# Will this change to a Trainium2 kernel pass its check?

The kernel runs 3 model parts in a row (w2v, aftf, olmo1) on the 8 cores of one Trainium2 chip. It is written with Tile and Bass and kept as a source tree under src/, which a build step joins into one file. The check builds it, runs it in the instruction-level simulator with the race detector on, and compares the outputs with a reference. The source before the change passes.

## The change

~~~diff
--- a/src/aftf/groups.py
+++ b/src/aftf/groups.py
@@ -1,7 +1,7 @@
 from types import SimpleNamespace
 from src.aftf.config import BA, BM, BUP, EPS, GA, GM, MINE
 ENTER = SimpleNamespace(T=MINE, at=0, z="zg2", h="x1_s", vec="vec2", gain=GA, bias=BA, banks=(4, 5))
-PROJECT = SimpleNamespace(T=MINE, mix="mix2_d", w=("wo2a", "wo2b"), bias_row=None, halves=(0, 2), xb="xC", x="xC", z="zg2", scratch="stg2", row=1, eps=EPS, after="bd2")
+PROJECT = SimpleNamespace(T=MINE, mix="mix2_d", w=("wo2a", "wo2b"), bias_row=None, sums=(0, 1), turned=(2, 3), turn="turnC", xb="xC", x="xC", z="zg2", scratch="stg2", row=1, eps=EPS, after="bd2")
 def stripe(h):
     return SimpleNamespace(
         T=32, at=32 * h, z="zg2", h=f"h2_s{h}", vec="vec2", gain=GM, bias=BM, banks=((4, 5), (0, 2))[h], hd=f"h2_d{h}", wup="wup2", hid=f"hid2_{h}", bup=BUP,
--- a/src/aftf/plan.py
+++ b/src/aftf/plan.py
@@ -20,6 +20,7 @@
     "rden": (114 * KB, (128, 512), F32, 10, 10),
     "mix2_s": (119 * KB, (128, 8, 64), BF16, 10, 12),
     "mix2_d": (120 * KB, (128, 8, 64), BF16, 10, 12),
+    "turnC": (115 * KB, (128, 2, 256), BF16, 12, 12),
     "xC": (110 * KB, (64, 1024), F32, 8, 15),
     "zg2": (205 * KB, (64, 1024), BF16, 8, 15),
     **{f"h2_s{h}": (124 * KB + 512 + 512 * h, (128, 8, 32), BF16, 12, 14) for h in range(2)},
--- a/src/common/project.py
+++ b/src/common/project.py
@@ -1,31 +1,37 @@
 from src.common import norms
 from src.common.section import section
 from src.common.types import ACTF, ALU
-def matmuls(K, p, loads=()):
-    nc, a, T = K.nc, K.A, p.T
-    mix, ws = a[p.mix], [a[n] for n in p.w]
+def run(K, p, loads=()):
+    nc, a, T, ident = K.nc, K.A, p.T, K.A["ident"]
+    mix, ws, turn, x, xb, sc = a[p.mix], [a[n] for n in p.w], a[p.turn], a[p.x], a[p.xb], a[p.scratch][0 : p.T, p.row, :]
     with section(K, "project_" + p.x) as s:
-        for half, bank in enumerate(p.halves):
-            ps, cols = a.bank(bank)[0:T, :], slice(512 * half, 512 * half + 512)
-            if p.bias_row:
-                nc.tensor.matmul(ps, lhsT=a["ones"][0:1, 0:T], rhs=a[p.bias_row][0:1, cols], start=True, stop=False)
-                s.last(s.pe, a["ones"], a[p.bias_row])
-            for r in range(8):
-                mm = nc.tensor.matmul(ps, lhsT=mix[:, r, :], rhs=ws[r * len(ws) // 8][:, r % (8 // len(ws)), cols], start=r == 0 and not p.bias_row, stop=r == 7)
-                if half == r == 0:
-                    K.stream.put(K, s, loads, s.pe.tick(mm))
-            s.free(s.pe.tick(mm), a.pair[bank // 2])
-        s.last(s.pe, mix, *ws)
-def statistics(K, p):
-    nc, a, T = K.nc, K.A, p.T
-    x, xb, sc = a[p.x], a[p.xb], a[p.scratch][0:T, p.row, :]
-    with section(K, "stats_" + p.x) as s:
-        for half, bank in enumerate(p.halves):
-            ps, cols = a.bank(bank), slice(512 * half, 512 * half + 512)
-            s.dve.wait(s.dve.tick(nc.vector.tensor_tensor(out=x[:, cols], in0=xb[:, cols], in1=ps[0:T, :], op=ALU.add)))
-            s.last(s.dve, a.pair[bank // 2])
+        copied = []
+        for half, (clock, copy) in enumerate(((s.dve, nc.vector.tensor_copy), (s.act, nc.scalar.copy))):
+            ps = a.bank(p.sums[half])[:, 0 : 4 * T]
+            for j in range(4):
+                out, cols = ps[:, T * j : T * j + T], slice(512 * half + 128 * j, 512 * half + 128 * j + 128)
+                if p.bias_row:
+                    nc.tensor.matmul(out, lhsT=a[p.bias_row][0:1, cols], rhs=a["ones"][0:1, 0:T], start=True, stop=False)
+                    s.last(s.pe, a["ones"], a[p.bias_row])
+                for r in range(8):
+                    w = ws[r * len(ws) // 8][:, r % (8 // len(ws)), cols]
+                    mm = nc.tensor.matmul(out, lhsT=w, rhs=mix[:, r, :], start=r == 0 and not p.bias_row, stop=r == 7)
+                    if half == j == r == 0:
+                        K.stream.put(K, s, loads, s.pe.tick(mm))
+            clock.wait(s.pe.tick(mm))
+            copied.append(clock.tick(copy(turn[:, half, :], ps)))
+            s.last(clock, turn, a.pair[p.sums[half] // 2])
+        for half in range(2):
+            ps, cols = a.half(p.turned[half])[0:T, 0:512], slice(512 * half, 512 * half + 512)
+            s.pe.wait(copied[half])
+            for j in range(4):
+                mm = nc.tensor.transpose(ps[:, 128 * j : 128 * j + 128], turn[:, half, T * j : T * j + T], ident[:, :])
+            s.dve.wait(s.pe.tick(mm))
+            s.dve.wait(s.dve.tick(nc.vector.tensor_tensor(out=x[:, cols], in0=xb[:, cols], in1=ps, op=ALU.add)))
+            s.last(s.dve, a.pair[p.turned[half] // 2])
             ready = s.dve.tick(nc.vector.bn_stats(out=sc[:, 2 + 6 * half : 8 + 6 * half], in_=x[:, cols]))
         norms.rstd(s, nc, sc, p.eps, a["power"][0:T, 0:1], norms.mean_var(s, nc, sc, ready))
+        s.last(s.pe, mix, turn, ident, *ws)
         s.last(s.dve, x, xb)
         s.last(s.pool, a["power"], a[p.scratch])
 def norm(K, p):
--- a/src/schedule.py
+++ b/src/schedule.py
@@ -39,8 +39,7 @@
         attend.steps(K, both, 12, rest, head=lambda s: w2v_enter.tiles(K, s))
         scatter(K, "mixA_d", "mixA_s")
         attend.steps(K, both, 3, rest, kept=attend.FLIPS, loads={0: olmo1_load.gate_up(K, "up_l0", "up_h0", "up_l1")})
-        project.matmuls(K, A)
-        project.statistics(K, A)
+        project.run(K, A)
         aftf_load.columns(K)
         project.norm(K, A)
         project.columns(K, A)
@@ -65,9 +64,8 @@
         project.columns(K, aftf_groups.ENTER)
         x1 = gather(K, "x1_d", "x1_s", later=True)
         enter.residual(K, a["yA"])
-        project.matmuls(K, B)
+        project.run(K, B)
         near.weigh(K)
-        project.statistics(K, B)
         near.flip(K)
         project.norm(K, B)
         project.columns(K, B)
@@ -79,8 +77,7 @@
         olmo1_fold.run(K, "gate", 0)
         tables.load(K, ACTF.Gelu_apprx_tanh)
         mlp.run(K, B, (0, 1), loads=aftf_load.late(K, 1))
-        project.matmuls(K, P, aftf_load.up(K) + aftf_load.down(K))
-        project.statistics(K, P)
+        project.run(K, P, aftf_load.up(K) + aftf_load.down(K))
         project.norm(K, P)
         mlp.run(K, B, (2,))
         for p in (C, D):
--- a/src/w2v/groups.py
+++ b/src/w2v/groups.py
@@ -4,7 +4,7 @@
 def names(g, banks):
     n = g.name
     return SimpleNamespace(
-        T=g.mine, mix=f"mix{n}_d", w=("wo1",), bias_row="bo1", halves=((0, 2), (6, 7))["AB".index(n)], xb=f"x{n}b", x="x" + n, z="zg", h=f"h{n}_s", scratch="stg1", row="AB".index(n), vec="vec1", gain=GM, bias=BM, eps=EPS,
+        T=g.mine, mix=f"mix{n}_d", w=("wo1",), bias_row="bo1", sums=((0, 1), (6, 7))["AB".index(n)], turned=((2, 3), (0, 1))["AB".index(n)], turn="turn" + n, xb=f"x{n}b", x="x" + n, z="zg", h=f"h{n}_s", scratch="stg1", row="AB".index(n), vec="vec1", gain=GM, bias=BM, eps=EPS,
         after="bd1", banks=banks, hd=f"h{n}_d", wup="wup1", hid="hid" + n, bup=BUP, wdn="wdn1", ps=f"p{n}_s", pd=f"p{n}_d", y="y" + n, at=0,
     )
 GROUP = {"A": names(A, (5, 7)), "B": names(B, (4, 5))}
--- a/src/w2v/plan.py
+++ b/src/w2v/plan.py
@@ -44,6 +44,8 @@
     **{f"pB_d{h}": (143 * KB + 6144 * h, (128, 8, 384), BF16, 11, 13) for h in range(2)},
     "yA": (193 * KB, (64, 1024), BF16, 8, 10),
     "yB": (195 * KB, (96, 1024), BF16, 13, 14),
+    "turnA": (112 * KB, (128, 2, 256), BF16, 4, 7),
+    "turnB": (119 * KB, (128, 2, 384), BF16, 8, 9),
     "rows0": (22 * KB, (1, 2304), BF16, 0, 0),
     "rows1": (27 * KB, (1, 2688), BF16, 0, 1),
     "vec0": (198 * KB + 576, (128, 18), F32, 0, 2),
~~~

## Review

The diff places a new tile turnC at 115 KB in src/aftf/plan.py, for phase 12. Which tiles share those bytes, and in which phases do they live?

~~~text
$ cat -n src/aftf/plan.py | sed -n '1,60p'
1	from src.common.types import BF16, F32
2	KB = 1024
3	PLAN = {
4	    "pos": (42 * KB, (128, 4, 512), BF16, 2, 9),
5	    "nearT": (156 * KB + 256, (128, 1280), BF16, 8, 10),
6	    "wq2": (22 * KB, (128, 8, 128), BF16, 6, 10),
7	    "wk2": (24 * KB, (128, 8, 128), BF16, 6, 10),
8	    "wv2": (20 * KB, (128, 8, 128), BF16, 6, 10),
9	    "wup2": (26 * KB, (128, 8, 512), BF16, 12, 14),
10	    "wdn2": (34 * KB, (128, 4, 1024), BF16, 12, 14),
11	    "wo2a": (165 * KB, (128, 4, 1024), BF16, 8, 12),
12	    "wo2b": (173 * KB, (128, 4, 1024), BF16, 9, 12),
13	    "x1_s": (123 * KB + 512, (128, 8, 64), BF16, 8, 10),
14	    "x1_d": (135 * KB, (128, 8, 512), BF16, 7, 10),
15	    "heT": (62 * KB, (128, 512), BF16, 10, 10),
16	    "hvT": (63 * KB, (128, 512), BF16, 10, 10),
17	    "sig": (64 * KB, (128, 512), BF16, 10, 10),
18	    "heN": (65 * KB, (128, 4, 128), BF16, 10, 10),
19	    "hvN": (66 * KB, (128, 4, 128), BF16, 10, 10),
20	    "rden": (114 * KB, (128, 512), F32, 10, 10),
21	    "mix2_s": (119 * KB, (128, 8, 64), BF16, 10, 12),
22	    "mix2_d": (120 * KB, (128, 8, 64), BF16, 10, 12),
23	    "xC": (110 * KB, (64, 1024), F32, 8, 15),
24	    "zg2": (205 * KB, (64, 1024), BF16, 8, 15),
25	    **{f"h2_s{h}": (124 * KB + 512 + 512 * h, (128, 8, 32), BF16, 12, 14) for h in range(2)},
26	    **{f"h2_d{h}": ((127 + 4 * h) * KB, (128, 8, 256), BF16, 10, 14) for h in range(2)},
27	    **{f"hid2_{h}": ((155 + 2 * h) * KB, (128, 4, 256), BF16, 14, 14) for h in range(2)},
28	    **{f"p2_{h}_s{j}": ((165 + 8 * h + 2 * j) * KB, (128, 8, 128), BF16, 14, 15) for h in range(2) for j in range(2)},
29	    **{f"p2_{h}_d{j}": ((169 + 8 * h + 2 * j) * KB, (128, 8, 128), BF16, 13, 15) for h in range(2) for j in range(2)},
30	    "y2": (42 * KB, (64, 1024), BF16, 15, 17),
31	    "bo2": (199 * KB, (64, 1024), BF16, 2, 8),
32	    "bd2": (201 * KB, (64, 1024), BF16, 2, 15),
33	    "vec2": (197 * KB + 160, (128, 40), F32, 0, 15),
34	    "rows20": (159 * KB, (1, 2432), BF16, 0, 5),
35	    "rows21": (165 * KB, (1, 2560), BF16, 0, 5),
36	    "stg2": (197 * KB + 512, (128, 3, 16), F32, 4, 15),
37	    "negmax": (198 * KB + 512, (128, 8), F32, 0, 10),
38	    "bkrow": (198 * KB + 128, (1, 128), BF16, 0, 10),
39	}
~~~

In src/aftf/plan.py turnC takes (2 x 256 x 2 bytes) 1 KB from 115 KB; xC ends at 114 KB, rden lives in 10 and mix2_s starts at 119 KB, so no overlap within this file. The diff also puts turnA at 112 KB (4 to 7) and turnB at 119 KB (8 to 9) in src/w2v/plan.py. Which tiles there share 112 to 122 KB, and when?

~~~text
$ cat -n src/w2v/plan.py | sed -n '1,75p'
1	from src.common.types import BF16, F32
2	KB = 1024
3	PLAN = {
4	    **{f"xt{t}": ((46 + 2 * t) * KB, (128, 1024), BF16, 0, 0) for t in range(5)},
5	    "xe1": (56 * KB, (80, 1024), BF16, 0, 0),
6	    "sq": (147 * KB + 512, (128, 4, 1024), BF16, 0, 0),
7	    "h0_s": (58 * KB, (128, 8, 80), BF16, 0, 1),
8	    "h0_0": (0, (128, 8, 640), BF16, 0, 2),
9	    "h0_1": (10 * KB, (128, 8, 640), BF16, 0, 2),
10	    "wq1": (121 * KB, (128, 8, 128), BF16, 0, 2),
11	    "wk1": (123 * KB, (128, 8, 128), BF16, 0, 2),
12	    "wv1": (125 * KB, (128, 8, 128), BF16, 0, 2),
13	    "vT": (190 * KB, (128, 640), BF16, 1, 2),
14	    "qA": (135 * KB, (128, 512), BF16, 0, 6),
15	    "qB": (136 * KB, (128, 768), BF16, 0, 6),
16	    "kT0": (137 * KB + 512, (128, 1280), BF16, 0, 6),
17	    "kT1": (156 * KB + 256, (128, 1280), BF16, 0, 7),
18	    "v": (140 * KB, (128, 10, 128), BF16, 0, 6),
19	    "p0": (142 * KB + 512, (128, 640), BF16, 2, 6),
20	    "p1": (142 * KB + 1792, (128, 640), BF16, 2, 6),
21	    "p2": (142 * KB + 3072, (128, 640), BF16, 2, 6),
22	    "p3": (142 * KB + 4352, (128, 640), BF16, 2, 6),
23	    **{f"pT{i}": ((181 * KB, 147 * KB + 512)[i // 2] + 4480 * (i % 2), (128, 5, 448), BF16, 2, 6) for i in range(4)},
24	    "wo1": (70 * KB, (128, 8, 1024), BF16, 0, 7),
25	    "wup1": (86 * KB, (128, 8, 512), BF16, 0, 9),
26	    "wdn1": (94 * KB, (128, 4, 1024), BF16, 0, 11),
27	    "xA": (102 * KB, (64, 1024), F32, 0, 8),
28	    "xB": (106 * KB, (96, 1024), F32, 0, 13),
29	    "xAb": (110 * KB, (64, 1024), BF16, 0, 5),
30	    "xBb": (195 * KB, (96, 1024), BF16, 0, 9),
31	    "mixA_s": (114 * KB, (128, 8, 64), BF16, 2, 4),
32	    "mixA_d": (115 * KB, (128, 8, 64), BF16, 0, 4),
33	    "mixB_s": (116 * KB, (128, 8, 96), BF16, 3, 7),
34	    "mixB_d": (117 * KB + 512, (128, 8, 96), BF16, 0, 7),
35	    "hA_s": (121 * KB, (128, 8, 64), BF16, 4, 6),
36	    "hB_s": (122 * KB, (128, 8, 96), BF16, 7, 9),
37	    "hA_d": (127 * KB, (128, 8, 512), BF16, 0, 6),
38	    "hB_d": (143 * KB, (128, 8, 768), BF16, 7, 9),
39	    "hidA": (159 * KB, (128, 4, 512), BF16, 6, 6),
40	    "hidB": (159 * KB, (128, 4, 768), BF16, 9, 11),
41	    **{f"pA_s{h}": (165 * KB + 4096 * h, (128, 8, 256), BF16, 6, 7) for h in range(2)},
42	    **{f"pA_d{h}": (173 * KB + 4096 * h, (128, 8, 256), BF16, 0, 8) for h in range(2)},
43	    **{f"pB_s{h}": (181 * KB + 6144 * h, (128, 8, 384), BF16, 12, 13) for h in range(2)},
44	    **{f"pB_d{h}": (143 * KB + 6144 * h, (128, 8, 384), BF16, 11, 13) for h in range(2)},
45	    "yA": (193 * KB, (64, 1024), BF16, 8, 10),
46	    "yB": (195 * KB, (96, 1024), BF16, 13, 14),
47	    "rows0": (22 * KB, (1, 2304), BF16, 0, 0),
48	    "rows1": (27 * KB, (1, 2688), BF16, 0, 1),
49	    "vec0": (198 * KB + 576, (128, 18), F32, 0, 2),
50	    "vec1": (197 * KB, (128, 40), F32, 0, 13),
51	    "bo1": (66 * KB, (1, 1024), BF16, 0, 7),
52	    "bd1": (68 * KB, (96, 1024), BF16, 0, 13),
53	    "st1": (62 * KB + 512, (128, 6, 16), F32, 0, 1),
54	    "stg1": (197 * KB + 768, (128, 2, 16), F32, 4, 13),
55	    "att1": (63 * KB, (128, 22, 4), F32, 2, 6),
56	    "zg": (64 * KB, (96, 1024), BF16, 4, 7),
57	}
~~~

The hunks of src/schedule.py replace matmuls and statistics by run in three places. What stands around the old matmuls and statistics for group B?

~~~text
$ cat -n src/schedule.py | sed -n '1,80p'
1	from src.aftf import enter, mix, near
2	from src.aftf import groups as aftf_groups
3	from src.aftf import load as aftf_load
4	from src.aftf import plan as aftf_plan
5	from src.common import arena, consts, exchange, finish, mlp, project, stores, tables, warm
6	from src.common.context import Kernel
7	from src.common.types import ACTF
8	from src.olmo1 import down, gateup
9	from src.olmo1 import enter as olmo1_enter
10	from src.olmo1 import fold as olmo1_fold
11	from src.olmo1 import load as olmo1_load
12	from src.olmo1 import plan as olmo1_plan
13	from src.w2v import attend, load, qkv
14	from src.w2v import enter as w2v_enter
15	from src.w2v import config as w2v
16	from src.w2v import plan as w2v_plan
17	from src.w2v.groups import GROUP
18	PLAN = {**consts.PLAN, **w2v_plan.PLAN, **aftf_plan.PLAN, **olmo1_plan.PLAN}
19	def run(tc, ins, outs):
20	    nc = tc.nc
21	    with nc.sbuf_tensor("arena", [128, arena.SIZE // 4], arena.F32) as slab:
22	        K = Kernel(tc, ins, outs, arena.Arena(nc, slab, PLAN))
23	        with tc.manual_schedule():
24	            stages(K)
25	def stages(K):
26	    a, load_ = K.A, K.stream.issue
27	    A, B, (C, D), P = GROUP["A"], GROUP["B"], aftf_groups.STRIPES, aftf_groups.PROJECT
28	    load_(K, "first", load.first(K))
29	    load.entered(K)
30	    consts.make(K)
31	    qkv.zeros(K)
32	    load_(K, "late_rows", load.late_rows(K) + aftf_load.rows(K))
33	    K.read_rank()
34	    with exchange.round_of(K, 5, "h0_1", "mixA_d", "hA_d", "pA_d0", "pA_d1"):
35	        w2v_enter.rows_first(K)
36	        gather(K, "h0_1", "h0_s")
37	        both = attend.Attend(K, (w2v.A, w2v.B))
38	        rest = qkv.Rest(K, load.project(K) + load.kept(K) + load.up(K) + load.down(K) + load.after(K) + aftf_load.positions(K) + aftf_load.after(K) + olmo1_load.vectors(K))
39	        attend.steps(K, both, 12, rest, head=lambda s: w2v_enter.tiles(K, s))
40	        scatter(K, "mixA_d", "mixA_s")
41	        attend.steps(K, both, 3, rest, kept=attend.FLIPS, loads={0: olmo1_load.gate_up(K, "up_l0", "up_h0", "up_l1")})
42	        project.matmuls(K, A)
43	        project.statistics(K, A)
44	        aftf_load.columns(K)
45	        project.norm(K, A)
46	        project.columns(K, A)
47	        gather(K, "hA_d", "hA_s")
48	        attend.steps(K, both, 5, rest)
49	        tables.load(K, ACTF.Gelu_apprx_tanh)
50	        olmo1_load.cast(K)
51	        mlp.run(K, A, range(4), range(4), dve=False, loads=olmo1_load.gate_up(K, "up_h1") + aftf_load.early(K) + olmo1_load.gate_up(K, "gate_l0"))
52	        olmo1_fold.run(K, "up", 0)
53	        olmo1_fold.run(K, "up", 1)
54	        scatter(K, "pA_d0", "pA_s0")
55	        project.bias(K, A)
56	        mlp.run(K, A, downs=range(4, 8), dve=False)
57	        pA = scatter(K, "pA_d1", "pA_s1", later=True)
58	        attend.steps(K, both, 6, rest, loads={4: aftf_load.late(K, 0)})
59	        pA()
60	    with exchange.round_of(K, 6, "mixB_d", "x1_d", "hB_d", "mix2_d", "h2_d0", "h2_d1"):
61	        scatter(K, "mixB_d", "mixB_s")
62	        finish.run(K, A, ("stg2", 0))
63	        warm.run(K, 9)
64	        enter.run(K, a["yA"])
65	        project.columns(K, aftf_groups.ENTER)
66	        x1 = gather(K, "x1_d", "x1_s", later=True)
67	        enter.residual(K, a["yA"])
68	        project.matmuls(K, B)
69	        near.weigh(K)
70	        project.statistics(K, B)
71	        near.flip(K)
72	        project.norm(K, B)
73	        project.columns(K, B)
74	        x1()
75	        gather(K, "hB_d", "hB_s")
76	        project.bias(K, B)
77	        mix.run(K, olmo1_load.gate_up(K, "gate_h0"))
78	        scatter(K, "mix2_d", "mix2_s")
79	        olmo1_fold.run(K, "gate", 0)
80	        tables.load(K, ACTF.Gelu_apprx_tanh)
~~~

The diff puts turnB at 119 to 120.5 KB (2 x 384 x 2 bytes), so its last 512 bytes lie on mix2_d, which starts at 120 KB; exchange.round_of in src/schedule.py line 60 names mix2_d at the start of the round, before project for B. Offset and shape in src/w2v/plan.py give mixB_d up to 119 KB. What does round_of promise the peers, and does gather or scatter wait for arrival?

~~~text
$ cat -n src/common/exchange.py | sed -n '1,80p'
1	from contextlib import contextmanager
2	from concourse import mybir
3	from concourse.replica_groups import get_cc_xor_peer_info
4	from src.common.section import whole
5	from src.common.types import CORES, GROUPS
6	@contextmanager
7	def round_of(K, transfers, *filled):
8	    outs = [whole(K.A[n]) for n in filled]
9	    with K.tc.collective(replica_groups=GROUPS, shared_outs=outs, sems=transfers) as cc:
10	        K.round = (cc, iter(cc.sems))
11	        yield
12	        assert next(K.round[1], None) is None, "the round has transfers left"
13	def send(K, dst, src, later, **how):
14	    cc, sems = K.round
15	    arrived = next(sems)
16	    with K.nc.named_scope("send_" + src.tensor.name):
17	        inc = cc.remote_dma_broadcast_einops(dst, src, remote_sem=arrived, **how)
18	        if later:
19	            return lambda: cc.wait_inc(arrived, inc, acquire=[dst], block_collective=True)
20	        cc.wait_inc(arrived, inc, acquire=[dst])
21	def gather(K, dst, src, later=False):
22	    flat = src if len(src.shape) == 2 else src.rearrange("p k t -> p (k t)")
23	    return send(K, dst, flat, later, repeat="R p c -> S p R c")
24	def scatter(K, dst, src, later=False):
25	    return send(K, dst, src, later, rearrange="R p S c -> S p R c")
26	def to_root(K, dst, parts, queue):
27	    cc, sems = K.round
28	    arrived = next(sems)
29	    for place, src in parts(0):
30	        queue.dma_start(out=place, in_=src)
31	    for arm in K.tc.SwitchCoreId([mybir.EngineType.Pool], n=128):
32	        rank = arm.logical % CORES
33	        if rank:
34	            peer = get_cc_xor_peer_info(arm.logical, rank)
35	            for place, src in parts(rank):
36	                cc.remote_dma(place, src, remote_sem=arrived, pid=peer.peer_pid, routing_id=peer.peer_routing_id, dma_engine_mask=peer.peer_dma_mask)
37	        else:
38	            masks = [get_cc_xor_peer_info(arm.logical + r, r).peer_dma_mask for r in range(1, CORES)]
39	            cc.wait_entry_barrier(synchronizes=[whole(dst)])
40	            cc.wait_inc(arrived, len(parts(0)) * sum(m.bit_count() for m in masks), acquire=[whole(dst)])
~~~

The diff calls a.half, a.bank and a.pair, and the plan gives each tile two phase numbers. Where are these defined, and where are the pair tiles and half views used in src/?

~~~text
$ grep -rnE '\.half\(|def (half|bank)|\.pair\b|def gather|def scatter|def get|def __getitem__' src
src/olmo1/down.py:18:            s.free(clock.tick(copy(dst, ps.rearrange("p (n s t) -> p n s t", n=2, s=8))), out, a.pair[half])
src/olmo1/down.py:21:    ps = a.half(6)[:, 0:256]
src/olmo1/down.py:28:        s.last(s.act, a["y1T"], a.pair[3])
src/olmo1/down.py:43:            rows = a.half(6 + n0 // 8)[0:32, 0 : 128 * min(8, tiles - n0)]
src/olmo1/down.py:49:        s.last(s.dve, yT, a.pair[2])
src/olmo1/down.py:50:        s.last(s.act, y, a.pair[3])
src/olmo1/gateup.py:9:            ps, sg = a.pair[j], a[f"sg{j}"]
src/olmo1/gateup.py:24:            s.free(done, a.pair[j], sg)
src/olmo1/enter.py:19:            ps = a.half(4 + half)
src/olmo1/enter.py:25:            s.free(clock.tick(step), z3, a.pair[2])
src/schedule.py:138:def gather(K, dst, src, later=False):
src/schedule.py:140:def scatter(K, dst, src, later=False):
src/common/warm.py:10:        s.last(s.pe, K.A["ident"], K.A.pair[3])
src/common/arena.py:23:        self.pair = [nc.alloc_psum_tensor(f"pair{i}", [128, 2, 512], F32) for i in range(PAIRS)]
src/common/arena.py:24:    def __getitem__(self, name):
src/common/arena.py:26:    def bank(self, i):
src/common/arena.py:27:        return self.pair[i // 2][:, i % 2, :]
src/common/arena.py:28:    def half(self, i):
src/common/arena.py:29:        return self.pair[i // 2][:, i % 2, :].bitcast(BF16)
src/common/mlp.py:28:            s.last(s.act, hid, a[p.vec], a.pair[3])
src/common/mlp.py:46:            s.last(e, out, a.pair[3])
src/common/project.py:17:            s.free(s.pe.tick(mm), a.pair[bank // 2])
src/common/project.py:26:            s.last(s.dve, a.pair[bank // 2])
src/common/project.py:47:            ps, chunks = a.half(p.banks[half]), (range(5), range(5, 8))[half]
src/common/project.py:63:            s.last(clock, h, vec, a.pair[p.banks[half] // 2])
src/common/finish.py:16:            s.last(e, parts[h], a.pair[0])
src/common/finish.py:18:            ps, cols = a.half(2 + h)[rows, 0:512], slice(512 * h, 512 * h + 512)
src/common/finish.py:31:        s.last(s.dve, x, y, a.pair[1])
src/common/exchange.py:21:def gather(K, dst, src, later=False):
src/common/exchange.py:24:def scatter(K, dst, src, later=False):
src/aftf/mix.py:41:        he = flip(K, s, a.half(3)[:, 0:512], heT, heN, heavy, s.dve, nc.vector.tensor_copy)
src/aftf/mix.py:42:        hv = flip(K, s, a.half(0)[:, 0:512], hvT, hvN, both, s.act, nc.scalar.copy)
src/aftf/mix.py:59:        s.last(s.dve, heT, hvT, sig, heN, hvN, rden, a["mix2_s"], vec, m, *a.pair[0:3])
src/aftf/mix.py:60:        s.last(s.act, heT, hvN, sig, vec, m, a["warm"], a["power"], a.pair[0], a.pair[1])
src/aftf/near.py:24:            ps = a.half(6 + r % 2)
src/aftf/near.py:31:        s.last(s.act, nearT, a.pair[3])
src/aftf/load.py:19:        s.last(s.dve, a["rows20"], a["bkrow"], a["vec2"], a.pair[2])
src/w2v/enter.py:42:        s.last(s.pe, a["rows0"], a["rows1"], a["ones"], a["ident"], a["xe1"], a["h0_0"], a["wk1"], a["xt0"], a["xt1"], a.pair[2])
src/w2v/enter.py:47:            s.free(mark, a["h0_0"], a.pair[0])
src/w2v/enter.py:49:            s.last(e, a["vec0"], st, a.pair[3])
(53 lines in all)
~~~

In src/common/exchange.py round_of hands mix2_d to tc.collective as shared_outs at the start, and gather and scatter call cc.wait_inc with acquire on their own destination; block_collective is set for later. On which engine does wait_inc wait, and what does block_collective do?

~~~text
$ grep -rnE 'block_collective|def wait_inc|shared_outs|def wait_entry_barrier|def collective\b|def remote_dma_broadcast_einops' lib/concourse
(library or docs, not printed)
~~~

The placing of turnB against mix2_d depends on how src/common/arena.py turns offsets and phases into memory. Does it check overlaps, and what are the tiles it returns? The previous lines showed PSUM pairs of two 512-column F32 banks and a half view bitcast to BF16.

~~~text
$ cat -n src/common/arena.py | sed -n '1,45p'
1	from src.common.types import BF16, F32
2	SIZE = 207 * 1024
3	PAIRS = 4
4	ROOT = {"y0_root": [1280, 1024], "y1_root0": [256, 1024], "y1_root1": [256, 1024], "y2_root": [256, 2048]}
5	def width(shape, dtype):
6	    n = 4 if dtype == F32 else 2
7	    for d in shape[1:]:
8	        n *= d
9	    return n
10	def check(plan):
11	    rows = [(o, o + width(s, t), a, b, n) for n, (o, s, t, a, b) in plan.items()]
12	    for i, (lo, hi, a, b, n) in enumerate(rows):
13	        assert hi <= SIZE and lo % 32 == 0, f"{n} ends at {hi}"
14	        for lo2, hi2, a2, b2, n2 in rows[:i]:
15	            assert hi <= lo2 or hi2 <= lo or b < a2 or b2 < a, f"{n} and {n2} share bytes in stages {max(a, a2)}..{min(b, b2)}"
16	class Arena:
17	    def __init__(self, nc, slab, plan):
18	        check(plan)
19	        base = nc.lookup_mloc(slab).addr
20	        self.t = {n: nc.alloc_sbuf_tensor_at(n, list(s), t, offset=base + o) for n, (o, s, t, _, _) in plan.items()}
21	        for name, shape in ROOT.items():
22	            self.t[name] = nc.dram_tensor(name, shape, BF16)
23	        self.pair = [nc.alloc_psum_tensor(f"pair{i}", [128, 2, 512], F32) for i in range(PAIRS)]
24	    def __getitem__(self, name):
25	        return self.t[name]
26	    def bank(self, i):
27	        return self.pair[i // 2][:, i % 2, :]
28	    def half(self, i):
29	        return self.pair[i // 2][:, i % 2, :].bitcast(BF16)
~~~

Grep pointed to lib/concourse/tile.py lines 655 to 806, where block_collective decides whether a wait on one of the block's own semaphores (not a kept one) executes on Pool; in src/common/arena.py check compares byte ranges and phases, and mix2_d starting at 10 passes beside turnB ending at 9. What orders peers' writes and local accesses to a shared_outs buffer?

~~~text
$ cat -n lib/concourse/tile.py | sed -n '734,812p'
(library or docs, not printed)
~~~

src/common/arena.py line 20 places each name as its own tensor at a fixed address. How do section, free and last in src/common/section.py, imported by src/common/project.py, order one tile's accesses against another's on the same bytes?

~~~text
$ cat -n src/common/section.py | sed -n '1,80p'
1	from contextlib import contextmanager
2	ENGINES = ("tensor", "scalar", "vector", "gpsimd")
3	def whole(t):
4	    return t[tuple(slice(None) for _ in t.shape)]
5	class Clock:
6	    def __init__(self, section, engine, sem):
7	        self.section, self.engine, self.sem, self.n, self.seen = section, engine, sem, 0, {}
8	    def tick(self, step):
9	        step.then_inc(self.sem, 1)
10	        self.n += 1
11	        return self, self.n
12	    def wait(self, *marks):
13	        for clock, n in marks:
14	            if clock.section is self.section and self.seen.get(clock, 0) < n:
15	                self.seen[clock] = n
16	                self.engine.wait_ge(clock.sem, n)
17	class Section:
18	    def __init__(self, nc, sems, done):
19	        self.done, self.at_end, self.loads = done, {}, {}
20	        self.sp = Clock(self, nc.sync, None)
21	        self.clocks = [Clock(self, getattr(nc, e), sem) for e, sem in zip(ENGINES, sems)]
22	        self.pe, self.act, self.dve, self.pool = self.clocks
23	    def free(self, mark, *tensors):
24	        self.done.setdefault((mark[0].sem, mark[1]), []).extend(map(whole, tensors))
25	    def last(self, clock, *tensors):
26	        for t in tensors:
27	            self.at_end[clock, t.name] = t
28	    def close(self):
29	        for (clock, _), t in self.at_end.items():
30	            self.free((clock, clock.n), t)
31	        for c in self.clocks:
32	            if c.n:
33	                self.done.setdefault((c.sem, c.n), [])
34	@contextmanager
35	def section(K, name):
36	    done = {}
37	    with K.nc.named_scope(name), K.tc.tile_critical(name=name, done=done):
38	        s = Section(K.nc, K.sems, done)
39	        yield s
40	        s.close()
~~~

The new run writes turnB between the x1 send and mix.run, and mix2_d is sent by peers after their mix.run. In src/aftf/mix.py, what does a core wait for before it fills mix2_s: x1_d alone, or also hB_d, which a core sends after turnB is read?

~~~text
$ cat -n src/aftf/mix.py | sed -n '1,64p'
1	from src.aftf.config import BQ, BV
2	from src.aftf.near import columns
3	from src.common.section import section
4	from src.common.types import ACTF, ALU, AX
5	def project(K, s, bank, w, bias_row=None):
6	    nc, a = K.nc, K.A
7	    x = a["x1_d"][:, :, :].rearrange("p r (k h i) -> p k h r i", k=8, h=2)
8	    ps = a.bank(bank)
9	    if bias_row is not None:
10	        nc.tensor.matmul(ps, lhsT=bias_row, rhs=a["ones"][:, :], start=True, stop=False)
11	    for k in range(8):
12	        step = nc.tensor.matmul(ps, lhsT=a[w][:, k, :], rhs=x[:, k], start=k == 0 and bias_row is None, stop=k == 7)
13	    return ps, s.pe.tick(step)
14	def flip(K, s, ps, src, dst, ready, clock, copy):
15	    nc = K.nc
16	    s.pe.wait(ready)
17	    for r in range(4):
18	        step = nc.tensor.transpose(ps[:, 128 * r : 128 * r + 128], src[:, 128 * r : 128 * r + 128], K.A["ident"][:, :])
19	    clock.wait(s.pe.tick(step))
20	    return clock.tick(copy(dst[:, :, :], ps.rearrange("p (r f) -> p r f", r=4)))
21	def weigh(K, s, bank, src, ready):
22	    nc = K.nc
23	    s.pe.wait(ready)
24	    for r in range(4):
25	        out, near = K.A.bank(bank)[:, 128 * r : 512], K.A["nearT"][:, columns(r)]
26	        step = nc.tensor.matmul(out, lhsT=src[:, r, :], rhs=near, start=r == 0, stop=r == 3, skip_group_check=True)
27	    return s.pe.tick(step)
28	def run(K, loads=()):
29	    nc, a = K.nc, K.A
30	    vec, m = a["vec2"], a["negmax"]
31	    heT, hvT, sig, heN, hvN, rden = (a[n] for n in ("heT", "hvT", "sig", "heN", "hvN", "rden"))
32	    with section(K, "mix") as s:
33	        k, full = project(K, s, 0, "wk2", a["bkrow"][:, :])
34	        s.dve.wait(full)
35	        top = s.dve.tick(nc.vector.tensor_reduce(out=m[:, 4:5], in_=k, axis=AX.X, op=ALU.max, negate=True))
36	        s.act.wait(top)
37	        heavy = s.act.tick(nc.scalar.activation(out=heT[:, :], in_=k, func=ACTF.Exp, bias=m[:, 4:5], scale=1.0))
38	        v, full = project(K, s, 1, "wv2")
39	        s.dve.wait(full, heavy)
40	        both = s.dve.tick(nc.vector.scalar_tensor_tensor(out=hvT[:, :], in0=v, scalar=vec[:, BV : BV + 1], in1=heT[:, :], op0=ALU.add, op1=ALU.mult))
41	        he = flip(K, s, a.half(3)[:, 0:512], heT, heN, heavy, s.dve, nc.vector.tensor_copy)
42	        hv = flip(K, s, a.half(0)[:, 0:512], hvT, hvN, both, s.act, nc.scalar.copy)
43	        nc.scalar.activation(out=a["warm"][:, :], in_=a["power"][:, :], func=ACTF.Sigmoid)
44	        s.dve.wait(weigh(K, s, 4, heN, he))
45	        part = s.dve.tick(nc.vector.reciprocal(rden[:, :], a.bank(4)))
46	        q, full = project(K, s, 2, "wq2")
47	        K.stream.put(K, s, loads, full)
48	        s.act.wait(full)
49	        gate = s.act.tick(nc.scalar.activation(out=sig[:, :], in_=q, func=ACTF.Sigmoid, bias=vec[:, BQ : BQ + 1], scale=1.0))
50	        s.dve.wait(part, gate)
51	        part = s.dve.tick(nc.vector.tensor_tensor(out=rden[:, :], in0=rden[:, :], in1=sig[:, :], op=ALU.mult))
52	        s.dve.wait(weigh(K, s, 5, hvN, hv), part)
53	        dst = a["mix2_s"][:, :, :].rearrange("p s (h i) -> p h s i", h=2)
54	        for h in range(2):
55	            two = lambda t: t[:, 256 * h : 256 * h + 256].rearrange("p (s i) -> p s i", i=32)
56	            step = nc.vector.tensor_tensor(out=dst[:, h], in0=two(rden), in1=two(a.bank(5)), op=ALU.mult)
57	        s.dve.tick(step)
58	        s.last(s.pe, a["x1_d"], a["wk2"], a["wv2"], a["wq2"], a["bkrow"], a["ones"], a["ident"], a["nearT"])
59	        s.last(s.dve, heT, hvT, sig, heN, hvN, rden, a["mix2_s"], vec, m, *a.pair[0:3])
60	        s.last(s.act, heT, hvN, sig, vec, m, a["warm"], a["power"], a.pair[0], a.pair[1])
~~~

src/aftf/mix.py reads x1_d and not hB_d, and src/common/section.py orders only local accesses. By lib/concourse/tile.py lines 739 to 806 the marker of a default wait_inc on one of the block's own semaphores (not a kept one) executes nothing itself; later local accesses of the acquired buffer are among what waits for the arrivals. Does the library refuse at build a local access that overlaps a declared shared_outs buffer, or is it left to the race detector?

~~~text
$ grep -rnE '(overlap|alias|same bytes|touch|accesses|shares).*(shared_outs|shared_out|landing|remote|peer)|(shared_outs|peers?).*(overlap|alias|same bytes|may race|races|refuse)' lib/concourse
(library or docs, not printed)
~~~

That grep showed no build refusal for overlapping local accesses, so refusal is not excluded. An earlier grep pointed to lib/concourse/tile.py lines 607 to 692 for tokens, sends and shared_outs. Does a declared buffer's ready signal wait only for accesses traced before the block, and what does the text require of local accesses after it?

~~~text
$ cat -n lib/concourse/tile.py | sed -n '586,664p'
(library or docs, not printed)
~~~

lib/concourse/tile.py lines 603 to 630 say that readiness of data is declared with acquire or acquire_for_writing and does not come from the token; they place the ready signal on Pool and do not answer the question on local accesses. Open: that question, build-time refusal, and the PSUM handling in project.run. Does the check report the turnB and mix2_d overlap?

## Verdict

1. The change computes the projection transposed, copies it to turnA, turnB or turnC, and transposes it back. turnB is 2 x 384 x 2 = 1536 bytes from 119 KB, so its last 512 bytes lie on mix2_d, at 120 KB.
2. arena.check compares declared stages: turnB 8-9, mix2_d 10-12. It passes this pair, but schedule.py line 60 offers mix2_d to the peers before project.run for B. Before, B had no tile there; mixB_d ends at 119 KB.
3. What could guard it: a peer sends mix2_d after its mix.run. mix.py reads x1_d (view on line 7, matmul on line 12), not hB_d. This core sends x1 (line 66) before project B (line 68). x1() on line 74 counts x1 arrivals alone. The hB wait is not executed: tile.py lines 739-746 and 802 make it a data dependency of hB_d. So a peer's mix2_d write is not ordered after this core's ACT copy into turnB half 1, or PE's reads of it.
4. section.py orders local accesses only, so it cannot hold a peer.
5. turnC (115-116 KB, stage 12) is clear of xC, rden and mix2_s; turnA (112-113 KB) is clear of xAb and mixA_s. The olmo1 plan was not read; arena.check compares its stages.
6. PSUM: project B uses pairs 3 and 0, named to last; semaphore waits join copies and transposes. Numerical effect and build refusal remain open, weighed as less likely. The remote write against turnB weighs most: data race.

Forecast: data race.

## The check

~~~text
tile_stack_w2v_aftf_olmo1.py: 39 modules, 1456 lines
E   concourse.bass_interp.WorkerRaceCondition: Worker process crashed during simulation: 1 (exit code 1), 2 (exit code 1), 3 (exit code 1), 4 (exit code 1), 5 (exit code 1), 6 (exit code 1), 7 (exit code 1), 8 (exit code 1)
E   Worker 1 raised bass_rust.RaceCondition: Multi-core race on timed_kernel/mix2_d_183: prior op issued by core 0, current op issued by core 3 (detected on core 0)
E   WRITE(timed_kernel/mix2_d_183) without proper synchronization with prior op READ(timed_kernel/turnB_154) which is core 0 PE instruction #791, but this WRITE is only synchronized with core 0 PE instructions through #711.
E   Prior Instruction I-1903 :  PE Matmult out=[dt.bfloat16@pair0_set+1408:[[2048, 96], [1, 128]]] in=[dt.bfloat16@timed_kernel/ident_94_set:[[128, 128], [1, 128]], dt.bfloat16@timed_kernel/turnB_154_set+672:[[768, 128], [1, 96]]] start_tensor_calc=True stop_tensor_calc=True is_transpose=True tile_size=(128, 128) tile_position=(0, 0)  update:S[steps_tensor]++1 layer=timed_kernel/project_xB
E   Current Instruction I-2090 :  PL RemoteDMABroadcastHostgenTriggerAnt wait:S[Activation_88]>=1 out=[dt.bfloat16@timed_kernel/mix2_d_183_set:[[512, 128], [1, 512]]] in=[dt.bfloat16@timed_kernel/mix2_s_182_set:[[512, 128], [1, 512]]] contiguous_bytes=128 remote_sem=113 remote_sem_name=collective_0_88 local_sem_update=SyncUpdate(sync_type='semaphore', id=128, ant_name='DMAHOSTGEN2_88', update_mode='sem-add-imm', update_value=16, update_reg=None) src_stride_d=128 src_stride_i=262144 src_stride_j=0 dst_stride_s=128 dst_stride_i=262144 dst_stride_j=0 dim_i=128 dim_j=1 dst_shared=False cce=0 cce_dtype=0 replica_group_size=8 port_peer_only=False  layer=timed_kernel/send_timed_kernel/mix2_s_182
E   Prior READ AP: PhysicalAccessPattern(ap=[[768, 128], [1, 96]], offset=672, dtype=dt.bfloat16, dynamic_ap_info=None, memref='timed_kernel/turnB_154', memsetref='timed_kernel/turnB_154_set', shape_register=None, bass_ap=None)
E   Current WRITE AP: PhysicalAccessPattern(ap=[[512, 128], [1, 64]], offset=192, dtype=dt.bfloat16, dynamic_ap_info=None, memref='timed_kernel/mix2_d_183', memsetref='timed_kernel/mix2_d_183_set', shape_register=None, bass_ap=None)
E   Shadow view of prior READ:1286
E   Shadow view of current WRITE:1477
E   Prior Instruction Traceback:
E     File "test_sim_stack_w2v_aftf_olmo1.py", line 1161, in test_tile_stack_w2v_aftf_olmo1
E       _rtest()
E     File "test_sim_stack_w2v_aftf_olmo1.py", line 867, in test_tile_stack_w2v_aftf_olmo1
E       _ret = tile_stack_w2v_aftf_olmo1_kernel(tc, ins, outs)
E     File "src/main.py:6, in tile_stack_w2v_aftf_olmo1_kernel
E       schedule__run(tc, ins, outs)
E     File "src/schedule.py:24, in schedule__run
E       schedule__stages(K)
E     File "src/schedule.py:67, in schedule__stages
E       common_project__run(K, B)
E     File "src/common/project.py:28, in common_project__run
E       mm = nc.tensor.transpose(ps[:, 128 * j : 128 * j + 128], turn[:, half, T * j : T * j + T], ident[:, :])
E   Current Instruction Traceback:
E     File "test_sim_stack_w2v_aftf_olmo1.py", line 1161, in test_tile_stack_w2v_aftf_olmo1
E       _rtest()
E     File "test_sim_stack_w2v_aftf_olmo1.py", line 867, in test_tile_stack_w2v_aftf_olmo1
E       _ret = tile_stack_w2v_aftf_olmo1_kernel(tc, ins, outs)
E     File "src/main.py:6, in tile_stack_w2v_aftf_olmo1_kernel
E       schedule__run(tc, ins, outs)
E     File "src/schedule.py:24, in schedule__run
E       schedule__stages(K)
E     File "src/schedule.py:76, in schedule__stages
E       schedule__scatter(K, "mix2_d", "mix2_s")
E     File "src/schedule.py:138, in schedule__scatter
E       return common_exchange__scatter(K, K.A[dst][:, :, :], K.A[src][:, :, :], later)
E     File "src/common/exchange.py:25, in common_exchange__scatter
E       return common_exchange__send(K, dst, src, later, rearrange="R p S c -> S p R c")
E     File "src/common/exchange.py:17, in common_exchange__send
E       inc = cc.remote_dma_broadcast_einops(dst, src, remote_sem=arrived, **how)
E     File "concourse/tile.py", line 989, in remote_dma_broadcast_einops
E     File "concourse/bass.py", line 830, in remote_dma_broadcast_einops
E   (The other workers' errors are in this exception's `raised`, and on stderr.)
1 failed
~~~

## Finding the cause

The check names PE's transpose read of turnB in project.run and a peer's mix2_d write, both expected from the 512-byte overlap. Bytes 114 to 115.5 KB look free in stages 8 and 9 in the w2v and aftf plans. Does src/olmo1/plan.py, imported by src/schedule.py, place anything there then?

~~~text
$ cat -n src/olmo1/plan.py | sed -n '1,60p'
1	from src.common.types import BF16, F32
2	KB = 1024
3	AT = {"gate_l0": (0, 3, 16), "gate_l1": (8, 4, 16), "up_l0": (46, 3, 16), "up_l1": (54, 3, 16), "up_h0": (26, 3, 6), "up_h1": (34, 6, 6), "gate_h0": (181, 10, 11), "gate_h1": (70, 13, 15)}
4	DOWN = {"dn00": (70, 16), "dn01": (78, 13), "dn10": (165, 16), "dn11": (26, 16)}
5	PLAN = {
6	    **{n: (o * KB, (128, 4, 1024), BF16, since, until) for n, (o, since, until) in AT.items()},
7	    **{n: (o * KB, (128, 2, 2048), BF16, since, 17) for n, (o, since) in DOWN.items()},
8	    **{f"ft{i}": ((16 + 2 * i) * KB, (128, 1024), BF16, 6, 15) for i in range(2)},
9	    "z3_s": (67 * KB, (128, 8, 32), BF16, 15, 16),
10	    "z3_d": (135 * KB, (128, 8, 256), BF16, 11, 16),
11	    **{f"hid3_s{q}": ((62 + q) * KB, (128, 2, 256), BF16, 16, 17) for q in range(4)},
12	    "sg0": (193 * KB, (128, 256), F32, 16, 16),
13	    "sg1": (194 * KB, (128, 256), F32, 16, 16),
14	    "y1T": (66 * KB, (128, 256), BF16, 15, 17),
15	    **{f"p3_s{h}": ((102 + o) * KB, (128, 8, n), BF16, 17, 17) for h, (o, n) in enumerate(((0, 256), (4, 128), (6, 128)))},
16	    **{f"p3_d{h}": ((127 + o) * KB, (128, 8, n), BF16, 16, 17) for h, (o, n) in enumerate(((0, 256), (4, 128), (6, 128)))},
17	    **{f"y3T{h}": (66 * KB + o, (128, n), BF16, 17, 17) for h, (o, n) in enumerate(((512, 256), (1024, 128), (1280, 128)))},
18	    **{f"y3_{h}": ((121 + o) * KB, (32, n), BF16, 17, 17) for h, (o, n) in enumerate(((0, 1024), (2, 512), (3, 512)))},
19	    "vec3": (197 * KB + 320, (128, 16), F32, 0, 15),
20	    "vec3_b": (197 * KB + 384, (128, 16), BF16, 0, 5),
21	}
~~~

src/schedule.py line 18 also merges consts.PLAN, and rounds name the buffers that peers may write. Which tiles does consts place, and which names do the round_of lines in src/ list?

~~~text
$ grep -rnE 'KB|round_of\(|[0-9]+ \* 1024' src
src/olmo1/plan.py:2:KB = 1024
src/olmo1/plan.py:6:    **{n: (o * KB, (128, 4, 1024), BF16, since, until) for n, (o, since, until) in AT.items()},
src/olmo1/plan.py:7:    **{n: (o * KB, (128, 2, 2048), BF16, since, 17) for n, (o, since) in DOWN.items()},
src/olmo1/plan.py:8:    **{f"ft{i}": ((16 + 2 * i) * KB, (128, 1024), BF16, 6, 15) for i in range(2)},
src/olmo1/plan.py:9:    "z3_s": (67 * KB, (128, 8, 32), BF16, 15, 16),
src/olmo1/plan.py:10:    "z3_d": (135 * KB, (128, 8, 256), BF16, 11, 16),
src/olmo1/plan.py:11:    **{f"hid3_s{q}": ((62 + q) * KB, (128, 2, 256), BF16, 16, 17) for q in range(4)},
src/olmo1/plan.py:12:    "sg0": (193 * KB, (128, 256), F32, 16, 16),
src/olmo1/plan.py:13:    "sg1": (194 * KB, (128, 256), F32, 16, 16),
src/olmo1/plan.py:14:    "y1T": (66 * KB, (128, 256), BF16, 15, 17),
src/olmo1/plan.py:15:    **{f"p3_s{h}": ((102 + o) * KB, (128, 8, n), BF16, 17, 17) for h, (o, n) in enumerate(((0, 256), (4, 128), (6, 128)))},
src/olmo1/plan.py:16:    **{f"p3_d{h}": ((127 + o) * KB, (128, 8, n), BF16, 16, 17) for h, (o, n) in enumerate(((0, 256), (4, 128), (6, 128)))},
src/olmo1/plan.py:17:    **{f"y3T{h}": (66 * KB + o, (128, n), BF16, 17, 17) for h, (o, n) in enumerate(((512, 256), (1024, 128), (1280, 128)))},
src/olmo1/plan.py:18:    **{f"y3_{h}": ((121 + o) * KB, (32, n), BF16, 17, 17) for h, (o, n) in enumerate(((0, 1024), (2, 512), (3, 512)))},
src/olmo1/plan.py:19:    "vec3": (197 * KB + 320, (128, 16), F32, 0, 15),
src/olmo1/plan.py:20:    "vec3_b": (197 * KB + 384, (128, 16), BF16, 0, 5),
src/schedule.py:34:    with exchange.round_of(K, 5, "h0_1", "mixA_d", "hA_d", "pA_d0", "pA_d1"):
src/schedule.py:59:    with exchange.round_of(K, 6, "mixB_d", "x1_d", "hB_d", "mix2_d", "h2_d0", "h2_d1"):
src/schedule.py:88:    with exchange.round_of(K, 7, "p2_0_d0", "p2_0_d1", "z3_d", "pB_d0", "pB_d1", "y0_root", "y1_root0"):
src/schedule.py:112:    with exchange.round_of(K, 9, *names):
src/common/arena.py:2:SIZE = 207 * 1024
src/common/consts.py:2:KB = 1024
src/common/consts.py:4:    "ident": (203 * KB, (128, 128), BF16, 0, 17),
src/common/consts.py:5:    "power": (203 * KB + 256, (128, 8), F32, 0, 17),
src/common/consts.py:6:    "warm": (203 * KB + 288, (128, 8), F32, 0, 17),
src/common/consts.py:7:    "ones": (204 * KB, (1, 512), BF16, 0, 17),
src/common/consts.py:8:    "ident_f": (64 * KB + 512, (128, 128), F32, 0, 0),
src/common/exchange.py:7:def round_of(K, transfers, *filled):
src/aftf/plan.py:2:KB = 1024
src/aftf/plan.py:4:    "pos": (42 * KB, (128, 4, 512), BF16, 2, 9),
src/aftf/plan.py:5:    "nearT": (156 * KB + 256, (128, 1280), BF16, 8, 10),
src/aftf/plan.py:6:    "wq2": (22 * KB, (128, 8, 128), BF16, 6, 10),
src/aftf/plan.py:7:    "wk2": (24 * KB, (128, 8, 128), BF16, 6, 10),
src/aftf/plan.py:8:    "wv2": (20 * KB, (128, 8, 128), BF16, 6, 10),
src/aftf/plan.py:9:    "wup2": (26 * KB, (128, 8, 512), BF16, 12, 14),
src/aftf/plan.py:10:    "wdn2": (34 * KB, (128, 4, 1024), BF16, 12, 14),
src/aftf/plan.py:11:    "wo2a": (165 * KB, (128, 4, 1024), BF16, 8, 12),
src/aftf/plan.py:12:    "wo2b": (173 * KB, (128, 4, 1024), BF16, 9, 12),
src/aftf/plan.py:13:    "x1_s": (123 * KB + 512, (128, 8, 64), BF16, 8, 10),
src/aftf/plan.py:14:    "x1_d": (135 * KB, (128, 8, 512), BF16, 7, 10),
(120 lines in all)
~~~

src/schedule.py was read to line 80. What does the rest of the order hold for the later rounds and for the tiles that use 114 to 116 KB, rden and turnC?

~~~text
$ cat -n src/schedule.py | sed -n '58,137p'
58	        pA()
59	    with exchange.round_of(K, 6, "mixB_d", "x1_d", "hB_d", "mix2_d", "h2_d0", "h2_d1"):
60	        scatter(K, "mixB_d", "mixB_s")
61	        finish.run(K, A, ("stg2", 0))
62	        warm.run(K, 9)
63	        enter.run(K, a["yA"])
64	        project.columns(K, aftf_groups.ENTER)
65	        x1 = gather(K, "x1_d", "x1_s", later=True)
66	        enter.residual(K, a["yA"])
67	        project.run(K, B)
68	        near.weigh(K)
69	        near.flip(K)
70	        project.norm(K, B)
71	        project.columns(K, B)
72	        x1()
73	        gather(K, "hB_d", "hB_s")
74	        project.bias(K, B)
75	        mix.run(K, olmo1_load.gate_up(K, "gate_h0"))
76	        scatter(K, "mix2_d", "mix2_s")
77	        olmo1_fold.run(K, "gate", 0)
78	        tables.load(K, ACTF.Gelu_apprx_tanh)
79	        mlp.run(K, B, (0, 1), loads=aftf_load.late(K, 1))
80	        project.run(K, P, aftf_load.up(K) + aftf_load.down(K))
81	        project.norm(K, P)
82	        mlp.run(K, B, (2,))
83	        for p in (C, D):
84	            project.columns(K, p)
85	            gather(K, p.hd, p.h)
86	        project.bias(K, P)
87	        mlp.run(K, B, (3,), (0, 1), dve=False)
88	    with exchange.round_of(K, 7, "p2_0_d0", "p2_0_d1", "z3_d", "pB_d0", "pB_d1", "y0_root", "y1_root0"):
89	        stores.send_stripes(K, a["y0_root"], w2v.A.stripes, a["yA"])
90	        mlp.run(K, C, range(4), range(4), loads=olmo1_load.gate_up(K, "gate_l1"), dve=False)
91	        scatter(K, "p2_0_d0", "p2_0_s0")
92	        mlp.run(K, C, downs=range(4, 8), dve=False)
93	        scatter(K, "p2_0_d1", "p2_0_s1")
94	        mlp.run(K, B, downs=(2, 3, 4))
95	        finish.run(K, C, ("stg2", 2), olmo1_load.gate_up(K, "gate_h1"))
96	        olmo1_enter.run(K, a["y2"])
97	        mlp.run(K, B, downs=(5, 6), dve=False)
98	        olmo1_enter.columns(K)
99	        z3 = gather(K, "z3_d", "z3_s", later=True)
100	        olmo1_fold.run(K, "gate", 1)
101	        mlp.run(K, B, downs=(7,), dve=False)
102	        mlp.run(K, D, range(4))
103	        tables.load(K, ACTF.Silu)
104	        z3()
105	        scatter(K, "pB_d0", "pB_s0")
106	        scatter(K, "pB_d1", "pB_s1")
107	        stores.send_rows(K, a["y1_root0"], (0, a["y2"][0:32, :]))
108	        gateup.quarter(K, 0, olmo1_load.down(K, "dn00", "dn01", "dn10", "dn11"))
109	        gateup.quarter(K, 1)
110	        finish.run(K, B)
111	    names = ("p2_1_d0", "p2_1_d1", "p3_d0", "p3_d1", "p3_d2", "y0_root", "y1_root1", "y2_root")
112	    with exchange.round_of(K, 9, *names):
113	        stores.send_stripes(K, a["y0_root"], w2v.B.stripes, a["yB"])
114	        gateup.quarter(K, 2)
115	        gateup.quarter(K, 3)
116	        down.residual(K)
117	        stores.store(K, *stores.stripe_moves(K, a["y0_root"], w2v.A.stripes), (K.outs[1][0:256, :], a["y1_root0"][:, :]))
118	        mlp.run(K, D, downs=range(8))
119	        scatter(K, "p2_1_d0", "p2_1_s0")
120	        scatter(K, "p2_1_d1", "p2_1_s1")
121	        stores.store(K, *stores.stripe_moves(K, a["y0_root"], w2v.B.stripes))
122	        for c in range(4):
123	            down.part(K, c)
124	            if c:
125	                scatter(K, f"p3_d{c - 1}", f"p3_s{c - 1}")
126	        finish.run(K, D)
127	        stores.send_rows(K, a["y1_root1"], (0, a["y2"][32:64, :]))
128	        down.total(K, 0)
129	        down.total(K, 1)
130	        stores.send_rows(K, a["y2_root"], (0, a["y3_0"][:, :]), (1024, a["y3_1"][:, :]))
131	        down.total(K, 2)
132	        stores.send_rows(K, a["y2_root"], (1536, a["y3_2"][:, :]))
133	        stores.store(K, (K.outs[1][256:512, :], a["y1_root1"][:, :]))
134	    stores.store(K, (K.outs[2][:, :], a["y2_root"][:, :]))
135	def gather(K, dst, src, later=False):
136	    return exchange.gather(K, K.A[dst][:, :, :], K.A[src][:, :, :], later)
137	def scatter(K, dst, src, later=False):
~~~

src/olmo1/plan.py has no tile in 114 to 115.5 KB in stages 8 and 9; consts starts at 203 KB apart from ident_f at 64.5 KB. src/schedule.py line 59 lists the second round's buffers, and the plans place none of them in that range. Does moving turnB there clear the race?

The message names core 0's PE transpose read of turnB (src/common/project.py line 28, called from src/schedule.py line 67) and core 3's mix2_d write, sent from src/schedule.py line 76. src/w2v/plan.py gives turnB 2 x 384 x 2 = 1536 bytes from 119 KB, so bytes 120 to 120.5 KB belong also to mix2_d. The second round offers mix2_d to the peers at line 59. Core 0 sends x1 before project.run for B; core 3 needs x1_d for mix.run and then sends mix2_d, with nothing that waits for core 0's transposes: the hB_d arrivals hold no read in mix.run. The stage numbers 8-9 and 10-12 satisfy arena.check but order no peer's write. The added line "turnB" in src/w2v/plan.py set it off.

~~~diff
--- a/src/w2v/plan.py
+++ b/src/w2v/plan.py
@@ -45,7 +45,7 @@
     "yA": (193 * KB, (64, 1024), BF16, 8, 10),
     "yB": (195 * KB, (96, 1024), BF16, 13, 14),
     "turnA": (112 * KB, (128, 2, 256), BF16, 4, 7),
-    "turnB": (119 * KB, (128, 2, 384), BF16, 8, 9),
+    "turnB": (114 * KB, (128, 2, 384), BF16, 8, 9),
     "rows0": (22 * KB, (1, 2304), BF16, 0, 0),
     "rows1": (27 * KB, (1, 2688), BF16, 0, 1),
     "vec0": (198 * KB + 576, (128, 18), F32, 0, 2),
~~~

The check likely passes. turnB then takes 114 to 115.5 KB, where mixA_s and mixA_d ended in stage 4, rden starts in 10 and turnC in 12; no round 6 buffer lies there. Remaining risk: an unseen fault in the PSUM transposes or the precision of the BF16 turn.

~~~text
tile_stack_w2v_aftf_olmo1.py: 39 modules, 1456 lines
Relative error of output 0 in the simulator: 3.752e-03
Relative error of output 1 in the simulator: 5.040e-03
Relative error of output 2 in the simulator: 6.097e-03
1 passed
~~~

## Why

In src/w2v/plan.py the change puts turnB at 119 KB. Its 1536 bytes per partition end at 120.5 KB, 512 bytes into mix2_d, which src/aftf/plan.py places at 120 KB. src/schedule.py names mix2_d in the round that opens before project.run for B. A core sends x1 before that call, and src/aftf/mix.py reads x1_d but not hB_d, so a peer can send mix2_d while turnB is in use. The check reported a RaceCondition: core 3's mix2_d write against core 0's PE transpose read of turnB. arena.check let the pair through, since stages 8-9 and 10-12 are disjoint. Moving turnB alone, to 114 KB, passed.

In these runs, turnB, used inside the round on bytes of mix2_d, raced with a peer's write, while the layouts without that overlap passed.

Read before the verdict: src/aftf/plan.py:1-60, src/w2v/plan.py:1-75, src/schedule.py:1-80, src/common/exchange.py:1-80, src/common/arena.py:1-45, lib/concourse/tile.py:734-812, src/common/section.py:1-80, src/aftf/mix.py:1-64, lib/concourse/tile.py:586-664.
